# Will this change to a Trainium2 kernel pass its check?

The kernel runs 3 model parts in a row (ditl, santa, persimmon) on the 8 cores of one Trainium2 chip. It is written with Tile and Bass and kept as a source tree under src/, which a build step joins into one file. The check builds it, runs it in the instruction-level simulator with the race detector on, and compares the outputs with a reference. The source before the change passes.

## The change

~~~diff
--- a/src/persimmon/keys.py
+++ b/src/persimmon/keys.py
@@ -1,23 +1,17 @@
-from src.common.groups import Groups
-from src.common.section import section
 from src.common.types import BF16
-def turn(env, m, ns, which, banks):
-    nc, a, c = env.nc, env.arena, env.consts
-    with section(env, "c_keys", which) as s:
-        groups = Groups(env, s, banks)
-        for n in ns:
-            kr = env.stream.get(f"c_k{n // 4}")
-            pair = kr[:, 2 * (n % 4) : 2 * (n % 4) + 2, :]
-            def matmuls(bank):
-                for i in range(8):
-                    last = nc.tensor.transpose(bank.bitcast(BF16)[:, i * 128 : (i + 1) * 128], pair[:, i // 4, (i % 4) * 128 : (i % 4 + 1) * 128], c.ident[:])
-                return last
-            eng, up, copy = ((nc.vector, s.dve, nc.vector.tensor_copy), (nc.scalar, s.act, nc.scalar.copy))[n % 2 and n < 11]
-            groups.run(matmuls, (eng, up, lambda bank: [copy(pair.rearrange("p g f -> p (g f)"), bank.bitcast(BF16))]))
-            if n % 4 == 3 or n == ns[-1]:
-                for up in (s.pe, s.dve, s.act):
-                    s.free(up, kr)
-        s.free(s.pe, c.ident)
-        s.free(s.dve, *a.banks(*banks))
-        s.free(s.act, *a.banks(*banks))
+def units(env, s, groups, ns):
+    nc, c = env.nc, env.consts
+    for n in ns:
+        kr = env.stream.get(f"c_k{n // 4}")
+        pair = kr[:, 2 * (n % 4) : 2 * (n % 4) + 2, :]
+        def matmuls(bank):
+            for i in range(8):
+                last = nc.tensor.transpose(bank.bitcast(BF16)[:, i * 128 : (i + 1) * 128], pair[:, i // 4, (i % 4) * 128 : (i % 4 + 1) * 128], c.ident[:])
+            return last
+        eng, up, copy = ((nc.vector, s.dve, nc.vector.tensor_copy), (nc.scalar, s.act, nc.scalar.copy))[n % 2 and n < 11]
+        bank = env.arena.psum[groups.banks[groups.at % len(groups.banks)]]
+        groups.run(matmuls, (eng, up, lambda bank: [copy(pair.rearrange("p g f -> p (g f)"), bank.bitcast(BF16))]))
+        s.free(up, kr, bank)
+        s.free(s.pe, kr)
+    s.free(s.pe, c.ident)
 
--- a/src/persimmon/layer.py
+++ b/src/persimmon/layer.py
@@ -1,4 +1,6 @@
 from src.common import consts, exchange
+from src.common.groups import Groups
+from src.common.section import section
 from src.persimmon import keys, ln, out, plan, prepare, proj, scores, softmax, values, weights
 from src.persimmon import rotate as turns
 def load(env):
@@ -10,7 +12,14 @@
     prepare.coefficients(env, env.persimmon)
     consts.ready_pool(env)
 def turn_keys(env, ns, which, banks=(6, 7, 4, 5)):
-    keys.turn(env, env.persimmon, ns, which, banks)
+    with section(env, "c_keys", which) as s:
+        keys.units(env, s, Groups(env, s, banks), ns)
+def turn_last_keys(env, ns, banks):
+    units, groups = iter(ns), []
+    def step(s, n):
+        groups or groups.append(Groups(env, s, banks))
+        keys.units(env, s, groups[0], [next(units) for _ in range(n)])
+    return step
 def load_projection(env, i):
     weights.projection(env, i)
 def load_values(env, js):
--- a/src/santa/attention.py
+++ b/src/santa/attention.py
@@ -94,7 +94,7 @@
         env.nc.tensor.wait_ge(a.s.act.sem, a.weighed[N - 1])
         products.run(a.s, 12)
     half(env, m, 1, 0, {1: values, N + 3: project})
-def other(env, m, second):
+def other(env, m, second, keys):
     def queries(a):
         for h in range(2):
             a.queries = qkv.queries(env, m, a.s, 0, h, 4 + h)
@@ -106,9 +106,12 @@
     def turn(a):
         a.nc.tensor.wait_ge(a.s.dve.sem, a.s.dve.n)
         second.turn(a.s, env.gains)
-    def keep_warm(a):
-        for _ in range(2):
-            warm.one(env, 3)
-        a.s.free(a.s.pe, env.consts.ones, env.consts.blocks)
-    half(env, m, 0, 1, {-1: queries, 1: keep_warm, 2: keep_warm, 3: keep_warm, 4: lambda a: out.add(env, m, a.s, 1, 0, env.ditl.y, 1), 5: norm, 7: lambda a: second.level(a.s), N + 3: turn})
+    def two_keys(a):
+        keys(a.s, 2)
+        a.copied = (a.s.dve.n, a.s.act.n)
+    def first_sums(a):
+        for count, n in zip((a.s.dve, a.s.act), a.copied):
+            env.nc.tensor.wait_ge(count.sem, n)
+        out.add(env, m, a.s, 1, 0, env.ditl.y, 1)
+    half(env, m, 0, 1, {-1: queries, 1: two_keys, 2: two_keys, 3: first_sums, 4: norm, 6: lambda a: second.level(a.s), 8: turn})
 
--- a/src/santa/layer.py
+++ b/src/santa/layer.py
@@ -44,10 +44,11 @@
             give(cc, 3, m, 1, i)
         env.stream.behind(*(getattr(m, f"po1{n}") for n in range(4)))
         weights.up(env, range(4))
+        weights.down(env, (0, 1))
     at = {name: env.pack_b.at[name][0] for name in env.pack_b.at}
     env.b_up, env.gains = at["b_up"], (at["g_m"], at["b_m"])
     gains, one, two = env.gains, ln.Second(env, m, 1, c.power3), ln.Second(env, m, 0, c.power4)
-    attention.other(env, m, one)
+    attention.other(env, m, one, persimmon.turn_last_keys(env, range(4), (1, 3)))
     landing = [getattr(m, f"zo0{n}")[:] for n in range(4)] + [m.h2s1a[:], m.h2s1b[:], m.h2s0[:], env.y0_all[:, :, :]]
     with tc.collective(replica_groups=ALL, shared_outs=landing, sems=6) as cc:
         exchange.gather(cc, 2, m.h2s1a[:], m.h21a[:], "R p k i -> S p R k i")
@@ -55,12 +56,11 @@
         exchange.gather(cc, 5, m.h2s1b[:], m.h21b[:], "R p k i -> S p R k i")
         out.products(env, out.Products(env, m, 0, (4, 5, 6, 7)), 12, 0)
         persimmon.coefficients(env)
-        persimmon.turn_keys(env, range(4), 1, (0, 1))
         out.add_bias(env, m, 1, 2, hold_pool=True)
         for i in range(4):
             give(cc, 0, m, 0, i)
         env.stream.behind(*(getattr(m, f"po0{n}") for n in range(4)))
-        weights.down(env, range(4))
+        weights.down(env, (2, 3))
         warm.up(env, 2, 7, 0)
         ffn.up_first(env, m, env.b_up)
         env.stream.pause()
--- a/src/santa/plan.py
+++ b/src/santa/plan.py
@@ -24,10 +24,10 @@
     "v": ([128, 6, 128], BF16, A + 34 * KB),
     "p": ([128, 3, 768], BF16, A + 18 * KB),
     "pt": ([128, 2, 768], BF16, A + 24 * KB),
-    "mixq": ([128, 2, 128], BF16, A + 52 * KB),
-    "nm": ([128, 12], F32, A + 52 * KB + 512),
-    "sums": ([128, 12], F32, A + 52 * KB + 576),
-    "rec": ([128, 12], F32, A + 52 * KB + 640),
+    "mixq": ([128, 2, 128], BF16, A + 67 * KB),
+    "nm": ([128, 12], F32, A + 67 * KB + 512),
+    "sums": ([128, 12], F32, A + 67 * KB + 576),
+    "rec": ([128, 12], F32, A + 67 * KB + 640),
     "mix0": ([128, 2, 384], BF16, A + 3 * KB + 512),
     "mix1": ([128, 2, 384], BF16, A + 2 * KB),
     "pairs32": ([128, 128], F32, A + 27 * KB),
~~~

## Review

The diff moves the key transposes of range(4) into attention.other on banks 1 and 3, and moves mixq, nm, sums and rec to A + 67 KB. In what order does half call its step hooks, and which PSUM banks do its own groups take?

~~~text
$ cat -n src/santa/attention.py | sed -n '1,80p'
1	from src.common import warm
2	from src.common.section import section
3	from src.common.types import ACT, AX, BF16, MAX
4	from src.santa import out, qkv
5	ITEMS = [(t, h) for t in (5, 4, 3, 2, 1, 0) for h in (0, 1)]
6	N = 6
7	class Attention:
8	    def __init__(self, env, m, s, g):
9	        self.env, self.m, self.s, self.nc, self.c, self.first = env, m, s, env.nc, env.consts, N * (1 - g)
10	        zero = [0] * (N + 5)
11	        self.maxed, self.weighed, self.turned, self.out, self.mixed, self.normed, self.back, self.last = (list(zero) for _ in range(8))
12	        self.values = self.queries = 0
13	    def item(self, i):
14	        return ITEMS[self.first + i]
15	    def column(self, t, i):
16	        return t[:, self.first + i : self.first + i + 1]
17	    def scores(self, i):
18	        nc, m, s, c, (t, h) = self.nc, self.m, self.s, self.c, self.item(i)
19	        pair, n = self.env.arena.bank(2 * (i % 2), 2), (t + 1) * 128
20	        q = m.q[:, h, t * 128 : (t + 1) * 128]
21	        nc.tensor.wait_ge(s.act.sem, max(self.weighed[i - 2], self.queries))
22	        for lo in range(0, n, 512):
23	            hi, bank = min(lo + 512, n), pair[:, lo // 512, :]
24	            last = nc.tensor.matmul(bank[:, : hi - lo], q, m.kt[:, lo:hi], start=True, stop=hi < n)
25	        last = nc.tensor.matmul(bank[:, n - 128 - lo : n - lo], c.ident[:], c.causal_t[:], start=False, stop=True)
26	        nc.vector.wait_ge(s.pe.sem, s.pe.up(last))
27	        flat = pair.rearrange("p b f -> p (b f)")[:, :n]
28	        self.maxed[i] = s.dve.up(nc.vector.tensor_reduce(out=self.column(m.nm, i), in_=flat, axis=AX, op=MAX, negate=True))
29	        nc.scalar.wait_ge(s.dve.sem, self.maxed[i])
30	        nc.scalar.wait_ge(s.pe.sem, self.turned[i - 3])
31	        self.weighed[i] = s.act.up(nc.scalar.activation(m.p[:, i % 3, :n], flat, ACT.Exp, bias=self.column(m.nm, i), accum_out=self.column(m.sums, i)))
32	    def turn(self, i):
33	        nc, m, s, c, n = self.nc, self.m, self.s, self.c, (self.item(i)[0] + 1) * 128
34	        bank = self.env.arena.bank(4 + i % 2).bitcast(BF16)
35	        nc.tensor.wait_ge(s.act.sem, self.weighed[i])
36	        nc.tensor.wait_ge(s.dve.sem, self.out[i - 2])
37	        for j in range(0, n, 128):
38	            last = nc.tensor.transpose(bank[:, j : j + 128], m.p[:, i % 3, j : j + 128], c.ident[:])
39	        self.turned[i] = s.pe.up(last)
40	        nc.vector.wait_ge(s.act.sem, self.weighed[i])
41	        s.dve.up(nc.vector.reciprocal(self.column(m.rec, i), self.column(m.sums, i)))
42	        nc.vector.wait_ge(s.pe.sem, self.turned[i])
43	        self.out[i] = s.dve.up(nc.vector.tensor_copy(m.pt[:, i % 2, :n], bank[:, :n]))
44	    def mix(self, i):
45	        nc, m, s, t = self.nc, self.m, self.s, self.item(i)[0]
46	        bank = self.env.arena.bank(6 + i % 2)[:, 0:128]
47	        nc.tensor.wait_ge(s.dve.sem, max(self.out[i], self.last[i - 2], self.values))
48	        for j in range(t + 1):
49	            last = nc.tensor.matmul(bank, m.pt[:, i % 2, j * 128 : (j + 1) * 128], m.v[:, j, :], start=j == 0, stop=j == t)
50	        self.mixed[i] = s.pe.up(last)
51	        nc.scalar.wait_ge(s.pe.sem, self.mixed[i])
52	        nc.scalar.wait_ge(s.dve.sem, self.out[i])
53	        self.normed[i] = s.act.up(nc.scalar.activation(m.mixq[:, i % 2, :], bank, ACT.Copy, scale=self.column(m.rec, i)))
54	    def finish(self, i):
55	        nc, m, s, c, (t, h) = self.nc, self.m, self.s, self.c, self.item(i)
56	        bank = self.env.arena.bank(6 + i % 2).bitcast(BF16)[:, 512:640]
57	        nc.tensor.wait_ge(s.act.sem, self.normed[i])
58	        self.back[i] = s.pe.up(nc.tensor.transpose(bank, m.mixq[:, i % 2, :], c.ident[:]))
59	        nc.vector.wait_ge(s.pe.sem, self.back[i])
60	        mix, full = (m.mix0, m.mix1)[t // 3], self.env.arena.bank(6 + i % 2).bitcast(BF16)
61	        first = 8 * (t % 3)
62	        for j in range(3):
63	            us = [u for u in range(first, first + 8) if u % 3 == j]
64	            at, n = 512 + 16 * (us[0] - first), len(us)
65	            src = full[:, at : at + 48 * n].rearrange("p (u i) -> p u i", i=48)[:, :, 0:16]
66	            dst = mix[:, h, 128 * j + 16 * (us[0] // 3) :][:, 0 : 16 * n].rearrange("p (u i) -> p u i", i=16)
67	            self.last[i] = s.dve.up(nc.vector.tensor_copy(dst, src))
68	        if i == N - 1:
69	            s.free(s.dve, mix)
70	def half(env, m, g, which, between):
71	    c = env.consts
72	    with section(env, f"b_attention{g}", which) as s:
73	        a = Attention(env, m, s, g)
74	        between.get(-1, lambda a: None)(a)
75	        for i in range(N + 4):
76	            for step, at in ((a.scores, i), (a.turn, i - 2), (a.mix, i - 3), (a.finish, i - 4)):
77	                if 0 <= at < N:
78	                    step(at)
79	            between.get(i, lambda a: None)(a)
80	        banks = env.arena.banks
~~~

half calls hook i after steps scores(i), turn(i-2), mix(i-3) and finish(i-4). With g = 0, first is 6, so t is at most 2, n at most 384, and the matmuls of lines 24 and 25 write one bank of each pair, 0 or 2. Which banks does half free at its end, and how did the old hooks of other use bank 3 and out.add?

~~~text
$ cat -n src/santa/attention.py | sed -n '79,116p'
79	            between.get(i, lambda a: None)(a)
80	        banks = env.arena.banks
81	        s.free(s.pe, m.q, m.kt, m.v, m.p, m.pt, m.mixq, c.ident, c.causal_t)
82	        s.free(s.dve, *banks(4, 5, 6, 7), at=a.last[N - 1])
83	        s.free(s.act, *banks(6, 7), at=a.normed[N - 1])
84	        s.free(s.dve, m.v, m.sums, m.rec, m.pt, *banks(0, 2))
85	        s.free(s.act, m.q, m.p, m.nm, m.sums, m.rec, m.mixq, *banks(0, 2))
86	def later(env, m, products):
87	    def values(a):
88	        a.values = qkv.values(env, m, a.s, 6)
89	        for _ in range(4):
90	            warm.one(env, 7)
91	        a.s.free(a.s.pe, env.consts.ones, env.consts.blocks)
92	    def project(a):
93	        env.nc.tensor.wait_ge(a.s.dve.sem, a.last[N - 1])
94	        env.nc.tensor.wait_ge(a.s.act.sem, a.weighed[N - 1])
95	        products.run(a.s, 12)
96	    half(env, m, 1, 0, {1: values, N + 3: project})
97	def other(env, m, second):
98	    def queries(a):
99	        for h in range(2):
100	            a.queries = qkv.queries(env, m, a.s, 0, h, 4 + h)
101	        a.s.free(a.s.pe, m.xs0, m.wf)
102	        a.s.free(a.s.act, m.bias)
103	    def norm(a):
104	        out.add(env, m, a.s, 1, 1, env.ditl.y, 3)
105	        second.spread(a.s)
106	    def turn(a):
107	        a.nc.tensor.wait_ge(a.s.dve.sem, a.s.dve.n)
108	        second.turn(a.s, env.gains)
109	    def keep_warm(a):
110	        for _ in range(2):
111	            warm.one(env, 3)
112	        a.s.free(a.s.pe, env.consts.ones, env.consts.blocks)
113	    half(env, m, 0, 1, {-1: queries, 1: keep_warm, 2: keep_warm, 3: keep_warm, 4: lambda a: out.add(env, m, a.s, 1, 0, env.ditl.y, 1), 5: norm, 7: lambda a: second.level(a.s), N + 3: turn})
~~~

Lines 82 to 85 name banks 0, 2, 4, 5, 6 and 7 in their frees but not 1 and 3; the old hooks passed 1 and 3 to out.add and 3 to warm.one. Two hazards are named: banks 1 and 3 passing from key transposes to out.add, and second.turn running at 8 before finish(5). From those calls: what does out.add write, and on which waits?

~~~text
$ cat -n src/santa/out.py | sed -n '1,64p'
1	from src.common import bias
2	from src.common.section import section
3	from src.common.types import ADD
4	ORDER = (0, 2, 1, 3)
5	def load(env, m):
6	    halves = [env.ins[name][h : h + 1024] for name in ("santa_b_o", "santa_b_down") for h in (0, 1024)]
7	    bias.load(env.nc.sync, m.brow, halves)
8	def build(env, m):
9	    nc, c = env.nc, env.consts
10	    nc.vector.memset(m.zeros[:], 0.0)
11	    for lo in (0, 64):
12	        rows = slice(lo, lo + 64)
13	        wide = lambda t: t[rows, rows].unsqueeze(1).broadcast_to([64, 2, 64])
14	        nc.vector.tensor_scalar_mul(m.pairs32[rows].rearrange("p (b f) -> p b f", b=2), wide(c.ident32), 0.5)
15	        nc.vector.tensor_copy(m.pairs16[rows].rearrange("p (b f) -> p b f", b=2), wide(c.ident))
16	class Products:
17	    def __init__(self, env, m, g, banks):
18	        self.env, self.m, self.g, self.banks, self.at, self.busy = env, m, g, banks, 0, {}
19	    def run(self, s, n, dve=True):
20	        nc, m, g, w, mix = self.env.nc, self.m, self.g, self.env.stream.get("b_o"), (self.m.mix0, self.m.mix1)[self.g]
21	        for _ in range(n):
22	            nb, j, b = ORDER[self.at // 3], self.at % 3, self.banks[self.at % len(self.banks)]
23	            count, value, before = self.busy.get(b, (None, 0, None))
24	            if before is s:
25	                nc.tensor.wait_ge(count.sem, value)
26	            bank, part = self.env.arena.bank(b), getattr(m, f"po{g}{nb}")
27	            for h in range(2):
28	                last = nc.tensor.matmul(bank, mix[:, h, 128 * j : 128 * j + 128], w[:, h, 512 * nb : 512 * nb + 512], start=h == 0, stop=h == 1)
29	            eng, count, copy = ((nc.scalar, s.act, nc.scalar.copy), (nc.vector, s.dve, nc.vector.tensor_copy))[self.at % 2 and dve]
30	            eng.wait_ge(s.pe.sem, s.pe.up(last))
31	            self.busy[b] = (count, count.up(copy(part[:, j, :], bank)), s)
32	            s.free(count, part)
33	            self.at += 1
34	        s.free(s.pe, mix, w)
35	    def free_own(self, s):
36	        for b in self.banks:
37	            count, value, section = self.busy.get(b, (None, 0, None))
38	            if section is s:
39	                s.free(count, self.env.arena.psum[b], at=value)
40	def products(env, p, n, which):
41	    with section(env, "b_out", which) as s:
42	        p.run(s, n)
43	        p.free_own(s)
44	def add(env, m, s, g, pair, x, b):
45	    nc, c = env.nc, env.consts
46	    ps, own, cols = env.arena.bank(b), slice(64 * g, 64 * g + 64), slice(512 * pair, 512 * pair + 512)
47	    nc.tensor.matmul(ps, m.pairs16[own], x[own, cols], start=True, stop=False, skip_group_check=True)
48	    halves = [(h, slice(64 * h, 64 * h + 48)) for h in range(2)]
49	    for h, rows in halves:
50	        nc.tensor.matmul(ps[rows], c.ones[32 * h : 32 * h + 1, 0:48], m.brow[32 * h : 32 * h + 1, cols], start=False, stop=False, skip_group_check=True)
51	    zs = [getattr(m, f"zo{g}{pair + 2 * h}") for h in range(2)]
52	    for t in range(3):
53	        for h, rows in halves:
54	            last = nc.tensor.matmul(ps[rows], c.fold[:, t, :], zs[h][:, t, :], start=False, stop=t == 2, skip_group_check=True)
55	    nc.vector.wait_ge(s.pe.sem, s.pe.up(last))
56	    n = s.dve.up(nc.vector.bn_stats(out=work(m, g)[:, 6 * pair : 6 * pair + 6], in_=ps))
57	    nc.scalar.wait_ge(s.dve.sem, n)
58	    x1 = (m.x10, m.x11)[g]
59	    s.act.up(nc.scalar.copy(x1[:, cols], ps))
60	    s.free(s.pe, m.pairs16, x, m.brow, c.ones, c.fold, *zs)
61	    s.free(s.dve, m.work)
62	    s.free(s.act, x1, *env.arena.banks(b))
63	def work(m, g):
64	    return m.work[:, 32 * g : 32 * g + 32]
~~~

add writes bank b with no wait of its own at lines 47 to 54, and before first_sums calls it on bank 1, PE waits for the DVE and ACT counts saved after the key groups. The diff imports Groups and section from src/common and names arena.psum, groups.at and groups.banks. In src/common/groups.py, how does Groups.run count and wait?

~~~text
$ grep -rnE '^ *(class|def|return|for|if|while|with|else|yield|self|s\.|last|up|eng|copy|nc|tc|count|env|bank|dve|act|pe).*|^.*(wait_ge|free|psum).*' src/common/groups.py
1:class Groups:
2:    def __init__(self, env, s, banks):
3:        self.env, self.s, self.banks, self.at = env, s, banks, 0
4:        self.freed = {b: None for b in banks}
5:    def run(self, matmuls, *outs):
7:        self.at += 1
8:        for count, n in self.freed[b] or ():
9:            self.env.nc.tensor.wait_ge(count.sem, n)
10:        bank = self.env.arena.bank(b)
12:        self.freed[b] = []
13:        for engine, count, f in outs:
14:            engine.wait_ge(self.s.pe.sem, n)
15:            for inst in f(bank):
16:                count.up(inst)
17:            self.freed[b].append((count, count.n))
18:        return bank
~~~

env.arena.psum is named in the diff, and psum, bank and banks of env.arena stand in lines 26, 39, 46 and 62 of out.py. Does arena.psum hold whole tiles per bank, and is anything else, such as the SBUF tiles moved to A + 67 KB, placed or checked in the arena file?

~~~text
$ cat -n src/common/arena.py | sed -n '1,60p'
1	from src.common.types import F32, KB, P
2	SLAB = 207 * KB
3	BANK = 512
4	class Arena:
5	    def __init__(self, nc, stack):
6	        self.nc = nc
7	        self.base = -(-nc.sbuf_base // 32) * 32
8	        self.slab = stack.enter_context(nc.sbuf_tensor("slab", [P, SLAB // 4], F32))
9	        assert nc.sbuf_base == self.base + SLAB
10	        pairs = [nc.alloc_psum_tensor(f"pair{i}", [P, 2, BANK], F32) for i in range(2)]
11	        self.psum = [pairs[0], pairs[0], pairs[1], pairs[1], *(nc.alloc_psum_tensor(f"bank{i}", [P, 1, BANK], F32) for i in range(4, 8))]
12	    def place(self, name, shape, dtype, at):
13	        size = 4 if dtype == F32 else 2
14	        for d in shape[1:]:
15	            size *= d
16	        assert at % 32 == 0 and at + size <= SLAB, (name, at, size)
17	        return self.nc.alloc_sbuf_tensor_at(name, list(shape), dtype, offset=self.base + at)
18	    def table(self, layer, rows):
19	        out = Table()
20	        for name, (shape, dtype, at) in rows.items():
21	            setattr(out, name, self.place(f"{layer}_{name}", shape, dtype, at))
22	        return out
23	    def bank(self, i, n=1):
24	        return self.psum[i][:, :, :] if n == 2 else self.psum[i][:, i % 2 if i < 4 else 0, :]
25	    def banks(self, *which):
26	        return list({id(self.psum[i]): self.psum[i] for i in which}.values())
27	class Table:
28	    pass
~~~

Groups.run makes PE wait for the last copies of the bank it takes, and records copy counts; bank(1) and bank(3) are the second halves of tiles pair0 and pair1, so banks(0, 2) frees them too. Open: what free records and what section waits for; who else lies at A + 52 KB and A + 67 KB. From the plan.py hunk: which tiles does src place near those offsets?

~~~text
$ grep -rnE '(A|B|C|W|S) \+ (4[4-9]|5[0-9]|6[0-9]|7[0-9]|8[0-9]) \* KB|^(A|B|C|W|S) =|"h2|"x1|"po|"zo|"work|c_k|w_down|"down|"up' src
src/ditl/plan.py:2:A = 4 * KB
src/ditl/plan.py:5:    "x1": ([128, 1024], F32, A + 2 * KB),
src/ditl/plan.py:7:    "work": ([128, 64], F32, A + 8 * KB),
src/ditl/plan.py:30:    "brow": ([128, 1024], BF16, A + 76 * KB),
src/ditl/plan.py:31:    "q": ([128, 2, 2, 8, 64], BF16, A + 44 * KB),
src/ditl/plan.py:32:    "k": ([128, 2, 2, 8, 64], BF16, A + 48 * KB),
src/ditl/plan.py:33:    "v": ([128, 8, 2, 65], BF16, A + 52 * KB),
src/ditl/plan.py:34:    "mw": ([128, 4, 128], BF16, A + 54 * KB + 256),
src/ditl/plan.py:35:    "mixq": ([128, 8, 128], BF16, A + 55 * KB + 256),
src/ditl/plan.py:36:    "rec": ([128, 4, 4], F32, A + 57 * KB + 256),
src/ditl/plan.py:37:    "mx": ([128, 2, 4], F32, A + 57 * KB + 320),
src/ditl/plan.py:38:    "mix0": ([128, 512], BF16, A + 58 * KB),
src/ditl/plan.py:39:    "mix1": ([128, 512], BF16, A + 59 * KB),
src/ditl/plan.py:40:    "mixes": ([128, 8, 2, 64], BF16, A + 60 * KB),
src/ditl/plan.py:41:    "h2": ([128, 8, 128], BF16, A + 62 * KB),
src/ditl/plan.py:42:    "gate0": ([128, 1024], F32, A + 68 * KB),
src/ditl/plan.py:43:    "gate1": ([128, 1024], F32, A + 72 * KB),
src/ditl/plan.py:44:    "tmp": ([128, 1024], F32, A + 80 * KB),
src/ditl/plan.py:45:    "z0": ([8, 2048], BF16, A + 84 * KB),
src/ditl/plan.py:46:    "z1": ([8, 4096], BF16, A + 88 * KB),
src/ditl/weights.py:17:    rows(env, "down", (7, 6, 10, 11, 0, 1, 2, 3), js)
src/main.py:13:        "santa_w_up": (None, EIGHT), "santa_b_up": (EIGHT,), "santa_w_down": (EIGHT, None),
src/common/section.py:2:ENGINES = ("pe", "act", "dve", "pool", "sp")
src/common/consts.py:4:    **{f"power{i}": ([P, 2], F32, 207 * KB - 256 + 32 * i) for i in range(5)},
src/santa/layer.py:20:    zs = [getattr(m, f"zo{g}{n}")[:] for n in out.ORDER[i - 1 : i + 1]] if i % 2 else None
src/santa/layer.py:21:    exchange.scatter(cc, slot + i // 2, getattr(m, f"zo{g}{nb}")[:], getattr(m, f"po{g}{nb}")[:], "R (S i) t f -> S (R i) t f", i=16, wait=i % 2 == 1, acquire=zs)
src/santa/layer.py:24:    landing = [m.xs0[:], m.xs1[:], m.kvs[:]] + [getattr(m, f"zo1{n}")[:] for n in range(4)]
src/santa/layer.py:45:        env.stream.behind(*(getattr(m, f"po1{n}") for n in range(4)))
src/santa/layer.py:51:    landing = [getattr(m, f"zo0{n}")[:] for n in range(4)] + [m.h2s1a[:], m.h2s1b[:], m.h2s0[:], env.y0_all[:, :, :]]
src/santa/layer.py:62:        env.stream.behind(*(getattr(m, f"po0{n}") for n in range(4)))
src/santa/plan.py:2:A = 4 * KB
src/santa/plan.py:6:    "wf": ([128, 8, 512], BF16, A + 44 * KB),
src/santa/plan.py:7:    "ga": ([128, 2, 2, 8], BF16, A + 58 * KB + 512),
src/santa/plan.py:8:    "ga32": ([128, 2, 2, 8], F32, A + 58 * KB + 576),
src/santa/plan.py:9:    "fold": ([128, 2, 256], F32, A + 59 * KB),
src/santa/plan.py:13:    "work": ([128, 64], F32, A + 8 * KB),
src/santa/plan.py:20:    "kvs": ([128, 8, 2, 96], BF16, A + 64 * KB),
src/santa/plan.py:27:    "mixq": ([128, 2, 128], BF16, A + 52 * KB),
src/santa/plan.py:28:    "nm": ([128, 12], F32, A + 52 * KB + 512),
src/santa/plan.py:29:    "sums": ([128, 12], F32, A + 52 * KB + 576),
(65 lines in all)
~~~

The printed rows place kvs at A + 64 KB with 8*2*96*2 = 3072 bytes, so it ends exactly at A + 67 KB; what follows it was not shown, and free and section are still open. From the plan.py hunk: which santa tiles overlap A + 67 KB to A + 67 KB + 688, and which lie at the former A + 52 KB?

~~~text
$ cat -n src/santa/plan.py | sed -n '1,65p'
1	from src.common.types import BF16, F32, KB
2	A = 4 * KB
3	T = A + 196 * KB
4	SLOTS = [A + (100 + 8 * i) * KB for i in range(12)]
5	TABLE = {
6	    "wf": ([128, 8, 512], BF16, A + 44 * KB),
7	    "ga": ([128, 2, 2, 8], BF16, A + 58 * KB + 512),
8	    "ga32": ([128, 2, 2, 8], F32, A + 58 * KB + 576),
9	    "fold": ([128, 2, 256], F32, A + 59 * KB),
10	    "rows": ([44, 128], BF16, A + 43 * KB),
11	    "cols": ([128, 44], F32, T + 6688),
12	    "bias": ([128, 4], F32, T + 6880),
13	    "work": ([128, 64], F32, A + 8 * KB),
14	    "brow": ([128, 1024], BF16, A),
15	    "xn": ([128, 1024], BF16, A + 6 * KB),
16	    **{f"xt{g}": ([128, 8, 48], BF16, A + 40 * KB + 768 * g) for g in range(2)},
17	    "xs0": ([128, 8, 8, 48], BF16, A + 12 * KB),
18	    "xs1": ([128, 8, 8, 48], BF16, A + 18 * KB),
19	    "kv": ([128, 2, 96], BF16, A + 42 * KB),
20	    "kvs": ([128, 8, 2, 96], BF16, A + 64 * KB),
21	    "q": ([128, 2, 768], BF16, A + 28 * KB),
22	    "kt": ([128, 768], BF16, A + 31 * KB),
23	    "vt": ([128, 768], BF16, A + 32 * KB + 512),
24	    "v": ([128, 6, 128], BF16, A + 34 * KB),
25	    "p": ([128, 3, 768], BF16, A + 18 * KB),
26	    "pt": ([128, 2, 768], BF16, A + 24 * KB),
27	    "mixq": ([128, 2, 128], BF16, A + 52 * KB),
28	    "nm": ([128, 12], F32, A + 52 * KB + 512),
29	    "sums": ([128, 12], F32, A + 52 * KB + 576),
30	    "rec": ([128, 12], F32, A + 52 * KB + 640),
31	    "mix0": ([128, 2, 384], BF16, A + 3 * KB + 512),
32	    "mix1": ([128, 2, 384], BF16, A + 2 * KB),
33	    "pairs32": ([128, 128], F32, A + 27 * KB),
34	    "pairs16": ([128, 128], BF16, A + 27 * KB + 512),
35	    "zeros": ([1, 128], BF16, A + 27 * KB + 768),
36	    **{f"po1{i}": ([128, 3, 512], BF16, SLOTS[5 + i // 2] + i % 2 * 3 * KB) for i in range(4)},
37	    **{f"po0{i}": ([128, 3, 512], BF16, A + (18, 21, 28, 31)[i] * KB) for i in range(4)},
38	    **{f"zo{g}{i}": ([128, 3, 512], BF16, SLOTS[8 + 2 * g + i // 2] + i % 2 * 3 * KB) for g in range(2) for i in range(4)},
39	    "x11": ([128, 1024], F32, A + 12 * KB),
40	    "x10": ([128, 1024], F32, A + 16 * KB),
41	    "xn21": ([128, 1024], BF16, A + 36 * KB),
42	    "xn20": ([128, 1024], BF16, A + 2 * KB),
43	    "h21a": ([128, 10, 48], BF16, A + 24 * KB),
44	    "h21b": ([128, 6, 48], BF16, A + 24 * KB + 960),
45	    "h20": ([128, 16, 48], BF16, A + 25 * KB + 512),
46	    "h2s1a": ([128, 8, 10, 48], BF16, A + 40 * KB),
47	    "h2s1b": ([128, 8, 6, 48], BF16, A + 47 * KB + 512),
48	    "h2s0": ([128, 8, 16, 48], BF16, A + 52 * KB),
49	    **{f"hid{g}{i}": ([128, 2, 384], BF16, A + (28 + 6 * g) * KB + 1536 * i) for g in range(2) for i in range(4)},
50	    **{f"part1{i}": ([128, 3, 512], BF16, (A + 20 * KB, SLOTS[11], SLOTS[11] + 3 * KB)[i]) for i in range(3)},
51	    **{f"part0{i}": ([128, 3, 512], BF16, A + (52 + 3 * i) * KB) for i in range(4)},
52	    **{f"z{i}": ([128, 3, 512], BF16, A + (64 + 3 * i) * KB) for i in range(4)},
53	    "ya": ([128, 512], BF16, A + 5 * KB),
54	    "yb": ([128, 512], BF16, A + 6 * KB),
55	    **{f"yo{i}": ([128, 512], BF16, SLOTS[3] + i * KB) for i in range(4)},
56	}
~~~

In this table z1 at A + 67 KB is the row that overlaps the moved tiles, and h2s0 and part00 at A + 52 KB overlapped the old ones; other plans are not settled by it. Every group in keys.units calls s.free, and half opens its section through the import of src/common/section. What does free keep when it is called twice on one tile, and does the section wait on entry?

~~~text
$ cat -n src/common/section.py | sed -n '1,60p'
1	from contextlib import contextmanager
2	ENGINES = ("pe", "act", "dve", "pool", "sp")
3	class Count:
4	    def __init__(self, sem):
5	        self.sem, self.n = sem, 0
6	    def up(self, inst, by=1):
7	        inst.then_inc(self.sem, by)
8	        self.n += by
9	        return self.n
10	class Section:
11	    def __init__(self, sems, done):
12	        self.done = done
13	        for name, sem in zip(ENGINES, sems):
14	            setattr(self, name, Count(sem))
15	    def free(self, count, *tensors, at=None):
16	        self.done.setdefault((count.sem, count.n if at is None else at), []).extend(t[:] for t in tensors)
17	@contextmanager
18	def section(env, name, which=0):
19	    done = {}
20	    s = Section(env.sems[which], done)
21	    with env.tc.tile_critical(name=name, done=done):
22	        yield s
23	        for e in ENGINES:
24	            c = getattr(s, e)
25	            if c.n:
26	                done.setdefault((c.sem, c.n), [])
~~~

free appends the tile under (semaphore, count) in a dictionary, so repeated frees are kept as separate entries; entry waits belong to tile_critical and were not shown. The diff moves second.turn from hook 9 to hook 8, before finish(5) at i = 9, which writes bank 7 and mix1 or mix0. From ln.Second in the santa layer hunk: which banks and tiles do spread, level and turn use, and on which waits?

~~~text
$ cat -n src/santa/ln.py | sed -n '1,80p'
1	from src.common import norm, warm
2	from src.common.section import section
3	from src.common.types import ACT, ADD, BF16, MUL
4	from src.santa import config as cfg
5	from src.santa import out
6	def halves(ap):
7	    return ap.rearrange("p k (g i) -> p g k i", g=2)[:, :, :, 0:48]
8	def first(env, m, x):
9	    nc, c, a = env.nc, env.consts, env.arena
10	    with section(env, "b_ln1") as s:
11	        ready = norm.normalise(nc, s, m.xn[:], norm.chunks(x), m.work, 3, cfg.EPS, c.minus_half, c.power2, idle=warm.pace(env, 7))[-1]
12	        banks = norm.places(env, 0, 8)
13	        one, two = norm.turn(nc, s, banks, [m.xn[:, k:1024:8] for k in range(8)], c.ident[:], [ready] * 2)
14	        for i, (eng, up, n, lo, hi, copy) in enumerate(((nc.vector, s.dve, one, 0, 5, nc.vector.tensor_copy), (nc.scalar, s.act, two, 5, 8, nc.scalar.copy))):
15	            eng.wait_ge(s.pe.sem, n)
16	            src = halves(a.bank(i).bitcast(BF16)[:, 0 : (hi - lo) * 128].rearrange("p (k t) -> p k t", k=hi - lo))
17	            for g in (1, 0):
18	                xt = (m.xt0, m.xt1)[g]
19	                up.up(copy(xt[:, lo:hi, :], src[:, g]))
20	                s.free(up, xt)
21	        nc.scalar.preload_act_table(ACT.Exp)
22	        s.free(s.dve, x, m.xn, m.work, c.power2, *a.banks(0))
23	        s.free(s.act, *a.banks(0))
24	        s.free(s.pe, c.ident, m.xn, c.ones, c.blocks, *a.banks(7))
25	        s.free(s.pool, c.power2, c.minus_half)
26	class Second:
27	    def __init__(self, env, m, g, power):
28	        self.env, self.m, self.g, self.nc, self.w, self.power = env, m, g, env.nc, out.work(m, g), power
29	    def spread(self, s):
30	        norm.aggregate(self.nc, s, self.w, 2)
31	        s.free(s.dve, self.m.work)
32	    def level(self, s, idle=lambda: None):
33	        m, c, g = self.m, self.env.consts, self.g
34	        x1, xn = ((m.x10, m.xn20), (m.x11, m.xn21))[g]
35	        norm.level(self.nc, s, xn[:], norm.chunks(x1), self.w, 2, cfg.EPS, c.minus_half, self.power, m.pairs32, self.env.arena.bank(0), idle)
36	        s.free(s.pe, m.pairs32)
37	        s.free(s.dve, x1, xn, m.work, self.power, *self.env.arena.banks(0))
38	        s.free(s.pool, self.power, c.minus_half)
39	    def turn(self, s, cols):
40	        nc, m, c, a, g = self.nc, self.m, self.env.consts, self.env.arena, self.g
41	        xn, (first, second) = (m.xn21, (m.h21a, m.h21b)) if g else (m.xn20, (m.h20, m.h20))
42	        for b, ks in ((0, range(0, 5)), (2, range(5, 8))):
43	            tiles = [a.bank(b).bitcast(BF16)[:, 128 * i : 128 * i + 128] for i in range(len(ks))]
44	            for dst, k in zip(tiles, ks):
45	                last = nc.tensor.transpose(dst, xn[:, 128 * k : 128 * k + 128], c.ident[:])
46	            n = s.pe.up(last)
47	            (nc.vector, nc.scalar)[b // 2].wait_ge(s.pe.sem, n)
48	            for src, k in zip(tiles, ks):
49	                for h in range(2):
50	                    tile = k + 8 * h
51	                    out = (m.h21b[:, k - 5 + 3 * h, :] if b else m.h21a[:, k + 5 * h, :]) if g else m.h20[:, tile, :]
52	                    gain, shift = (m.cols[:, i + tile : i + tile + 1] for i in cols)
53	                    if b == 0:
54	                        s.dve.up(nc.vector.tensor_scalar(out=out, in0=src[:, 64 * h : 64 * h + 48], scalar1=gain, scalar2=shift, op0=MUL, op1=ADD))
55	                    else:
56	                        s.act.up(nc.scalar.activation(out, src[:, 64 * h : 64 * h + 48], ACT.Identity, bias=shift, scale=gain))
57	        s.free(s.pe, xn, c.ident)
58	        s.free(s.dve, first, m.cols, *a.banks(0))
59	        s.free(s.act, second, m.cols, *a.banks(2))
~~~

turn writes banks 0 and 2 plus h21a and h21b at A + 24 KB, over pt[:, 0], whose last reader mix(4) stands at i = 7, ahead of the hook at 8; bank 7 and mix are untouched. Open: tiles of other plans at A + 67 KB, and whether c_k0 and down (0, 1) can land before attention.other. Where are the stream's slots, c_k tiles and placements set?

~~~text
$ grep -rnE 'A \+ 6[4-7] \* KB|\.place\(|c_k|b_o"|class Stream|stream\.(add|load|put|want|plan|push|pause|resume|behind|go|open)|SLOTS\[|SLOTS =|rows\(env, "' src
src/ditl/layer.py:21:    bias.load(nc.sync, m.brow, [env.ins[name][:] for name in ("ditl_b_o", "ditl_b_down")])
src/ditl/layer.py:47:        env.stream.behind(m.xt)
src/ditl/layer.py:65:    env.stream.behind(m.mix0, m.mix1)
src/ditl/weights.py:4:    env.stream.load(f"a_mod{part}", [128, cols.stop - cols.start], lambda t: [(t[:], env.ins["ditl_w_mod"][:, cols])], slot=(0, 6)[part])
src/ditl/weights.py:7:        env.stream.load(f"a_{name}{j}", [128, 4, 1024], lambda t, j=j: [(t[:], tiled(env.ins[f"ditl_w_{name}"], 4 * j, 4))], slot=slots[j])
src/ditl/weights.py:9:    env.stream.load("a_qkv", [128, 3, 8, 128], lambda t: [(t[:, i], env.ins[f"ditl_w_{n}"].rearrange("(p k) c -> p k c", k=8)) for i, n in enumerate("qkv")], slot=2)
src/ditl/weights.py:11:    rows(env, "o", (8, 9))
src/ditl/weights.py:15:        env.stream.load(f"a_up{j}", [128, 8, 512], lambda t, part=part: [(t[:], tiled(env.ins["ditl_w_up"], 0, 8, part))], slot=(10, 11, 0, 1, 2, 3, 4, 5)[j])
src/ditl/weights.py:17:    rows(env, "down", (7, 6, 10, 11, 0, 1, 2, 3), js)
src/common/arena.py:21:            setattr(out, name, self.place(f"{layer}_{name}", shape, dtype, at))
src/common/stream.py:3:SLOTS = 12
src/common/stream.py:6:class Stream:
src/common/stream.py:31:        t = self.env.arena.place(f"w_{name}", shape, BF16, at)
src/santa/layer.py:37:        env.stream.behind(m.xt0, m.kv)
src/santa/layer.py:45:        env.stream.behind(*(getattr(m, f"po1{n}") for n in range(4)))
src/santa/layer.py:62:        env.stream.behind(*(getattr(m, f"po0{n}") for n in range(4)))
src/santa/layer.py:66:        env.stream.pause()
src/santa/layer.py:73:        env.stream.pause()
src/santa/layer.py:78:        env.stream.pause()
src/santa/layer.py:103:        stream.pause()
src/santa/layer.py:110:        stream.pause()
src/santa/layer.py:115:        stream.pause()
src/santa/layer.py:120:        stream.pause()
src/santa/layer.py:121:        stream.behind(c.h, c.hp)
src/santa/plan.py:4:SLOTS = [A + (100 + 8 * i) * KB for i in range(12)]
src/santa/plan.py:20:    "kvs": ([128, 8, 2, 96], BF16, A + 64 * KB),
src/santa/plan.py:36:    **{f"po1{i}": ([128, 3, 512], BF16, SLOTS[5 + i // 2] + i % 2 * 3 * KB) for i in range(4)},
src/santa/plan.py:38:    **{f"zo{g}{i}": ([128, 3, 512], BF16, SLOTS[8 + 2 * g + i // 2] + i % 2 * 3 * KB) for g in range(2) for i in range(4)},
src/santa/plan.py:50:    **{f"part1{i}": ([128, 3, 512], BF16, (A + 20 * KB, SLOTS[11], SLOTS[11] + 3 * KB)[i]) for i in range(3)},
src/santa/plan.py:55:    **{f"yo{i}": ([128, 512], BF16, SLOTS[3] + i * KB) for i in range(4)},
src/santa/weights.py:3:    ins, load, shape = env.ins, env.stream.load, dict(p=128, k=8)
src/santa/weights.py:7:    env.stream.load("b_o", [128, 2, 2048], lambda t: [(t[:], tiled(env.ins["santa_w_o"], 0, 2))], slot=7)
src/santa/weights.py:11:        env.stream.load(f"b_up{j}", [128, 8, 512], lambda t, j=j, cols=cols: [(t[:], tiled(env.ins["santa_w_up"], 8 * (j % 2), 8, cols))], slot=j)
src/santa/weights.py:14:        env.stream.load(f"b_down{j}", [128, 2, 2048], lambda t, j=j: [(t[:], tiled(env.ins["santa_w_down"], 2 * j, 2))], slot=4 + j)
src/santa/ffn.py:27:        env.stream.go(nc.tensor)
src/santa/ffn.py:48:        env.stream.go(nc.tensor)
src/santa/ffn.py:67:        env.stream.go(nc.tensor)
src/santa/ffn.py:85:            env.stream.go(nc.tensor)
src/santa/out.py:6:    halves = [env.ins[name][h : h + 1024] for name in ("santa_b_o", "santa_b_down") for h in (0, 1024)]
src/santa/out.py:20:        nc, m, g, w, mix = self.env.nc, self.m, self.g, self.env.stream.get("b_o"), (self.m.mix0, self.m.mix1)[self.g]
(49 lines in all)
~~~

The matches put b_o in slot 7 and b_down j in slot 4 + j, so down (0, 1) takes slots 4 and 5, where po10 and po11 lie in slot 5; c_k was not placed by these lines, and the list was cut at 40. From the santa layer hunk: where are the c_k loads, the scatter of po1 and the landing of h2s0 ordered against attention.other?

~~~text
$ cat -n src/santa/layer.py | sed -n '12,80p'
12	def early(env):
13	    nc, m = env.nc, env.santa
14	    env.pack_b.turn(nc, env.arena.bank(3), env.consts.ident)
15	    fold.bias(env, m)
16	    weights.out(env)
17	    persimmon_weights.keys(env, (1, 2))
18	def give(cc, slot, m, g, i):
19	    nb = out.ORDER[i]
20	    zs = [getattr(m, f"zo{g}{n}")[:] for n in out.ORDER[i - 1 : i + 1]] if i % 2 else None
21	    exchange.scatter(cc, slot + i // 2, getattr(m, f"zo{g}{nb}")[:], getattr(m, f"po{g}{nb}")[:], "R (S i) t f -> S (R i) t f", i=16, wait=i % 2 == 1, acquire=zs)
22	def attention_half(env):
23	    tc, m, x, c = env.tc, env.santa, env.ditl.y, env.consts
24	    landing = [m.xs0[:], m.xs1[:], m.kvs[:]] + [getattr(m, f"zo1{n}")[:] for n in range(4)]
25	    with tc.collective(replica_groups=ALL, shared_outs=landing, sems=5) as cc:
26	        warm.up(env, 2, 7)
27	        ln.first(env, m, x)
28	        exchange.gather(cc, 0, m.xs1[:], m.xt1[:], "R p k i -> S p R k i")
29	        env.pack_b.out(env.nc, m.cols[:], "b_q", "b_m")
30	        fold.bias_out(env, m)
31	        qkv.keys_values(env, m)
32	        exchange.settle(env, m.xt1)
33	        exchange.gather(cc, 1, m.kvs[:], m.kv[:], "R p k t -> S p R k t")
34	        exchange.gather(cc, 2, m.xs0[:], m.xt0[:], "R p k i -> S p R k i")
35	        out.load(env, m)
36	        persimmon.load(env)
37	        env.stream.behind(m.xt0, m.kv)
38	        persimmon_weights.keys(env, (0,))
39	        persimmon.turn_keys(env, range(4, 12), 0)
40	        warm.up(env, 2, 3, 1)
41	        qkv.later(env, m)
42	        attention.later(env, m, out.Products(env, m, 1, (0, 1, 2, 3)))
43	        for i in range(4):
44	            give(cc, 3, m, 1, i)
45	        env.stream.behind(*(getattr(m, f"po1{n}") for n in range(4)))
46	        weights.up(env, range(4))
47	    at = {name: env.pack_b.at[name][0] for name in env.pack_b.at}
48	    env.b_up, env.gains = at["b_up"], (at["g_m"], at["b_m"])
49	    gains, one, two = env.gains, ln.Second(env, m, 1, c.power3), ln.Second(env, m, 0, c.power4)
50	    attention.other(env, m, one)
51	    landing = [getattr(m, f"zo0{n}")[:] for n in range(4)] + [m.h2s1a[:], m.h2s1b[:], m.h2s0[:], env.y0_all[:, :, :]]
52	    with tc.collective(replica_groups=ALL, shared_outs=landing, sems=6) as cc:
53	        exchange.gather(cc, 2, m.h2s1a[:], m.h21a[:], "R p k i -> S p R k i")
54	        exchange.settle(env, m.h21a)
55	        exchange.gather(cc, 5, m.h2s1b[:], m.h21b[:], "R p k i -> S p R k i")
56	        out.products(env, out.Products(env, m, 0, (4, 5, 6, 7)), 12, 0)
57	        persimmon.coefficients(env)
58	        persimmon.turn_keys(env, range(4), 1, (0, 1))
59	        out.add_bias(env, m, 1, 2, hold_pool=True)
60	        for i in range(4):
61	            give(cc, 0, m, 0, i)
62	        env.stream.behind(*(getattr(m, f"po0{n}") for n in range(4)))
63	        weights.down(env, range(4))
64	        warm.up(env, 2, 7, 0)
65	        ffn.up_first(env, m, env.b_up)
66	        env.stream.pause()
67	        out.sums(env, m, 0, 0, x, 0, 6)
68	        ditl.finish(env, cc, 4)
69	        with section(env, "b_ln2b", 1) as s:
70	            out.add(env, m, s, 0, 1, x, 7)
71	            two.spread(s)
72	        ffn.up(env, m, 1, 2, env.b_up, two.level)
73	        env.stream.pause()
74	        with section(env, "b_ln2c", 1) as s:
75	            two.turn(s, gains)
76	        exchange.gather(cc, 3, m.h2s0[:], m.h20[:], "R p k i -> S p R k i")
77	        ffn.up(env, m, 1, 3, env.b_up)
78	        env.stream.pause()
79	        out.add_bias(env, m, 0, 4)
80	def down(env, cc, slot, g, nb, i, between=None, then=None):
~~~

c_k0 is loaded at line 38, before attention.other, and the po1 scatter and behind stand before line 50; the h2s0 landing is listed after it at line 51 and handed to the collective at line 52. Line 36 runs persimmon.load before attention and line 57 coefficients after it. From those calls: which persimmon tiles lie near A + 67 KB, where is c_k placed, and which tiles does load touch?

~~~text
$ grep -rnE '(A|B) \+ (5[2-9]|6[0-9]|7[0-9]|8[0-9]) \* KB|\((5|6|7)[0-9] \+ .*KB|^[A-Z]+ =|slot=|at=|c_k|dma_start|def (load|coefficients|keys)|bias.load' src/persimmon
src/persimmon/config.py:2:EPS = 1e-5
src/persimmon/config.py:3:SCALE = 0.125
src/persimmon/config.py:4:KT = D // 128
src/persimmon/config.py:5:ROPE = 16
src/persimmon/layer.py:4:def load(env):
src/persimmon/layer.py:7:def coefficients(env):
src/persimmon/layer.py:14:def load_projection(env, i):
src/persimmon/layer.py:16:def load_values(env, js):
src/persimmon/layer.py:18:def load_output(env):
src/persimmon/layer.py:69:        env.nc.sync.dma_start(out=env.outs[2][:, :], in_=env.persimmon.ys[:].rearrange("p r f -> p (r f)"))
src/persimmon/plan.py:2:A = 4 * KB
src/persimmon/plan.py:3:T = A + 196 * KB
src/persimmon/plan.py:4:TABLE = {
src/persimmon/weights.py:1:def keys(env, js):
src/persimmon/weights.py:4:        env.stream.load(f"c_k{j}", [128, 8, 512], lambda t, j=j: [(t[:], w[:, 8 * j : 8 * j + 8, :])], slot=12 + j)
src/persimmon/weights.py:8:        env.stream.load(f"c_v{j}", [128, 8, 512], lambda t, j=j: [(t[:], w[:, 8 * j : 8 * j + 8, :])], slot=(8, 0, 1)[j])
src/persimmon/weights.py:11:    env.stream.load(f"c_w{n}", [128, 16, 256], lambda t: [(t[:], env.ins[f"persimmon_w_{n}"].rearrange("(p k) c -> p k c", k=16))], slot=9 + i)
src/persimmon/weights.py:13:    env.stream.load("c_o", [128, 16, 256], lambda t: [(t[:], env.ins["persimmon_w_o"].rearrange("(k p) c -> p k c", p=128))], slot=2)
src/persimmon/scores.py:4:    kr, bank = env.stream.get(f"c_k{j}"), a.bank(j)
src/persimmon/prepare.py:4:def load(env, m):
src/persimmon/prepare.py:7:        nc.sync.dma_start(out=m.bias[:, i, :], in_=broadcast(ins[f"persimmon_b_{n}"], 256, 48))
src/persimmon/prepare.py:8:    nc.sync.dma_start(out=m.bo[:], in_=broadcast(ins["persimmon_b_o"], 256, 48))
src/persimmon/prepare.py:10:        nc.sync.dma_start(out=m.gb[:, i, :], in_=ins[n][:].rearrange("(p k) -> p k", k=16))
src/persimmon/prepare.py:12:        nc.sync.dma_start(out=m.gains[:, i, :], in_=broadcast(ins[n], 64, 48))
src/persimmon/prepare.py:14:        nc.sync.dma_start(out=m.angle[:, i, :], in_=ins[n][:, :].broadcast_to([48, cfg.ROPE]))
src/persimmon/prepare.py:15:def coefficients(env, m):
src/persimmon/keys.py:6:    with section(env, "c_keys", which) as s:
src/persimmon/keys.py:9:            kr = env.stream.get(f"c_k{n // 4}")
~~~

The grep put c_k j in slot 12 + j and showed no persimmon row near A + 67 KB, where load or coefficients could collide; the address of slot 12 was not shown. Closed on read lines: banks 1 and 3, the x11 order, pt under h21a, slots 4 and 5. Open: norm.level's own waits, tile_critical's entry, the stream's queue. Does the changed kernel pass the check?

## Verdict

1. The change moves four groups of key transposes into attention.other on banks 1 and 3, runs out.add, norm, level and turn one hook earlier, loads b_down 0 and 1 earlier and moves mixq, nm, sums and rec.
2. Banks: with g = 0, n is at most 384, so scores write banks 0 and 2. Groups.run lines 8-9 order reuse between keys. out.add has no wait before its matmuls (out.py 47-54); first_sums supplies it, holding PE for the DVE and ACT counts taken after the second pair.
3. level at 6 writes bank 0 after turn(4) waited for weighed[4]. x11, copied by ACT at hooks 3 and 4, reaches DVE through normed[2] (i = 5), finish(2) and back[2] (i = 6).
4. turn at 8 writes bank 2 after turn(5) waited for weighed[5] at i = 7. h21a and h21b end at A + 25.5 KB, covering pt[:, 0] alone; mix(4) read it at i = 7, ahead on PE. finish(5) uses bank 7.
5. kvs ends at A + 67 KB; the moved tiles end at 67 KB + 688, before ditl gate0 at 68 KB. z1 is later.
6. b_down 0 and 1 take slots 4 and 5, behind po1; b_o keeps slot 7. c_k0 is loaded at line 38.
7. Weightiest risk: the bank 1 and 3 handover, closed by step 2. Open: tile_critical entry, stream queue and slot 12's address, likely harmless.

Forecast: passes.

## The check

~~~text
tile_stack_ditl_santa_persimmon.py: 50 modules, 2073 lines
Relative error of output 0 in the simulator: 2.409e-03
Relative error of output 1 in the simulator: 4.862e-03
Relative error of output 2 in the simulator: 5.117e-03
1 passed
~~~

## What the pass rests on

The check passed with relative errors up to 5.117e-03, as answered. The remaining question is which order carries the safety: out.add has no wait before its first matmul, and at i = 3 the PE waits in scores, turn and mix reach weighed[1] and out[0], both issued before hook 2. Does taking out the wait in first_sums leave bank 1 unordered?

The loop in first_sums holds PE until the DVE and ACT copies of the key transposes have left banks 1 and 3. The third transpose group, run in hook 2, sits in bank 1 and is copied out by DVE; the fourth waits for bank 3's earlier ACT copy, not for that one. At i = 3, PE waits for weighed[1] and out[0], both older than the copy. Without the loop, the start=True matmul of out.add at hook 3 should overwrite bank 1 unordered with the DVE read, likely a race named by the detector.

~~~diff
--- a/src/santa/attention.py
+++ b/src/santa/attention.py
@@ -110,8 +110,6 @@
         keys(a.s, 2)
         a.copied = (a.s.dve.n, a.s.act.n)
     def first_sums(a):
-        for count, n in zip((a.s.dve, a.s.act), a.copied):
-            env.nc.tensor.wait_ge(count.sem, n)
         out.add(env, m, a.s, 1, 0, env.ditl.y, 1)
     half(env, m, 0, 1, {-1: queries, 1: two_keys, 2: two_keys, 3: first_sums, 4: norm, 6: lambda a: second.level(a.s), 8: turn})
 
~~~

The expected hazard lies in PSUM pair0, bank 1, between the DVE tensor_copy of the third key group and the first PE matmul of out.add at hook 3 in src/santa/out.py line 47.

~~~text
tile_stack_ditl_santa_persimmon.py: 50 modules, 2071 lines
E   concourse.bass_interp.WorkerRaceCondition: Worker process crashed during simulation: 1 (exit code 1), 2 (exit code 1), 3 (exit code 1), 4 (exit code 1), 5 (exit code 1), 6 (exit code 1), 7 (exit code 1), 8 (exit code 1)
E   Worker 1 raised bass_rust.PsumBankConflict: PSUM bank conflict (core 0): PE WRITE(pair0) and the earlier DVE READ(pair0) both use PSUM bank 1, partitions 0-31, and nothing orders them: the earlier instruction is DVE instruction #208 and engine PE is only synchronized with DVE instructions through #207. Two engines may not access one 2048-byte PSUM bank within the same 32-partition quadrant at the same time, reads included and whether or not their bytes overlap (here partitions 0-127 on DVE and 0-127 on PE): the bank is one single-ported RAM per partition and the hardware does not arbitrate. On trn2 the NEFF runs to completion and NRT reports TRAINIUM_NC_ERROR_TYPE_PSUM_COLLISION (NRT_EXEC_COMPLETED_WITH_ERR, code 1004), a colliding read can return corrupted data and a colliding Activation or DVE write is mostly dropped; measured for every pairing of a PE write, an Activation read or write and a DVE read or write in one block, clean across quadrants and across banks. Order the two with a semaphore wait, or put them on different banks. (neuron-cc's scheduler fences such pairs, in a
E   Prior Instruction I-2770 : DVE TensorCopy wait:S[pe1]>=90 out=[dt.bfloat16@timed_kernel/w_c_k0_2203_set+2048:[[4096, 128], [1, 1024]]] in=[dt.bfloat16@pair0_set+1024:[[2048, 128], [1, 1024]]]  update:S[dve1]++1 layer=timed_kernel
E   Current Instruction I-2806 :  PE Matmult out=[dt.float32@pair0_set+512:[[1024, 128], [1, 512]]] in=[dt.bfloat16@timed_kernel/a_y_114_set+65536:[[1024, 64], [1, 512]], dt.bfloat16@timed_kernel/b_pairs16_1365_set+8192:[[128, 64], [1, 128]]] start_tensor_calc=True stop_tensor_calc=False tile_size=(64, 128) tile_position=(64, 0)  layer=timed_kernel
E   Prior READ AP: PhysicalAccessPattern(ap=[[2048, 128], [1, 1024]], offset=1024, dtype=dt.bfloat16, dynamic_ap_info=None, memref='pair0', memsetref='pair0_set', shape_register=None, bass_ap=None)
E   Current WRITE AP: PhysicalAccessPattern(ap=[[1024, 128], [1, 512]], offset=512, dtype=dt.float32, dynamic_ap_info=None, memref='pair0', memsetref='pair0_set', shape_register=None, bass_ap=None)
E   Prior Instruction Traceback:
E     File "test_sim_stack_ditl_santa_persimmon.py", line 1161, in test_tile_stack_ditl_santa_persimmon
E       _rtest()
E     File "test_sim_stack_ditl_santa_persimmon.py", line 867, in test_tile_stack_ditl_santa_persimmon
E       _ret = tile_stack_ditl_santa_persimmon_kernel(tc, ins, outs)
E     File "src/main.py:24, in tile_stack_ditl_santa_persimmon_kernel
E       schedule__run(env)
E     File "src/schedule.py:8, in schedule__run
E       santa_layer__attention_half(env)
E     File "src/santa/layer.py:51, in santa_layer__attention_half
E       santa_attention__other(env, m, one, persimmon_layer__turn_last_keys(env, range(4), (1, 3)))
E     File "src/santa/attention.py:114, in santa_attention__other
E       santa_attention__half(env, m, 0, 1, {-1: queries, 1: two_keys, 2: two_keys, 3: first_sums, 4: norm, 6: lambda a: second.level(a.s), 8: turn})
E     File "src/santa/attention.py:79, in santa_attention__half
E       between.get(i, lambda a: None)(a)
E     File "src/santa/attention.py:110, in two_keys
E       keys(a.s, 2)
E     File "src/persimmon/layer.py:21, in step
E       persimmon_keys__units(env, s, groups[0], [next(units) for _ in range(n)])
E     File "src/persimmon/keys.py:13, in persimmon_keys__units
E       groups.run(matmuls, (eng, up, lambda bank: [copy(pair.rearrange("p g f -> p (g f)"), bank.bitcast(common_types__BF16))]))
E     File "src/common/groups.py:15, in run
E       for inst in f(bank):
E     File "src/persimmon/keys.py:13, in <lambda>
E       groups.run(matmuls, (eng, up, lambda bank: [copy(pair.rearrange("p g f -> p (g f)"), bank.bitcast(common_types__BF16))]))
E   Current Instruction Traceback:
E     File "test_sim_stack_ditl_santa_persimmon.py", line 1161, in test_tile_stack_ditl_santa_persimmon
E       _rtest()
E     File "test_sim_stack_ditl_santa_persimmon.py", line 867, in test_tile_stack_ditl_santa_persimmon
E       _ret = tile_stack_ditl_santa_persimmon_kernel(tc, ins, outs)
E     File "src/main.py:24, in tile_stack_ditl_santa_persimmon_kernel
E       schedule__run(env)
E     File "src/schedule.py:8, in schedule__run
E       santa_layer__attention_half(env)
...
E       santa_out__add(env, m, a.s, 1, 0, env.ditl.y, 1)
E     File "src/santa/out.py:47, in santa_out__add
E       nc.tensor.matmul(ps, m.pairs16[own], x[own, cols], start=True, stop=False, skip_group_check=True)
E   (The other workers' errors are in this exception's `raised`, and on stderr.)
1 failed
~~~

## Why

In src/santa/attention.py, first_sums makes PE wait for the DVE and ACT counts saved after the last key copies, before out.add writes bank 1. With that loop the check passed. Without it all eight workers crashed, and worker 1 raised PsumBankConflict: the PE matmul at src/santa/out.py line 47 was unordered with the DVE copy that read pair0, bank 1. The loop's two waits were removed together, so the runs do not isolate the ACT wait; nor do they isolate the moved tiles or the earlier b_down loads. In these runs out.add, which has no wait ahead of its first matmul, held where no key copy read its bank in that section, or where PE had awaited those copies, and failed where one DVE copy stayed unordered.

Read before the verdict: src/santa/attention.py:1-80, src/santa/attention.py:79-116, src/santa/out.py:1-64, src/common/arena.py:1-60, src/santa/plan.py:1-65, src/common/section.py:1-60, src/santa/ln.py:1-80, src/santa/layer.py:12-80.
